# Will this change to a Trainium2 kernel pass its check?

The kernel runs 3 model parts in a row (ditl, santa, persimmon) on the 8 cores of one Trainium2 chip. It is written with Tile and Bass and kept as a source tree under src/, which a build step joins into one file. The check builds it, runs it in the instruction-level simulator with the race detector on, and compares the outputs with a reference. The source before the change passes.

## The change

~~~diff
--- a/src/persimmon/layer.py
+++ b/src/persimmon/layer.py
@@ -34,17 +34,21 @@
 def score(env):
     placed = []
     def step(s, t):
+        if t == 1:
+            placed.append(turns.place(env, env.persimmon, s))
+        if t == 2:
+            placed.pop()()
+            scores.part(env, env.persimmon, s, 0)
+            scores.part(env, env.persimmon, s, 1)
+    return step
+def exponents(env):
+    def step(s, t):
         if t == 0:
-            placed.append(turns.place(env, env.persimmon, s))
-        if t == 1:
-            placed.pop()()
-        for j in ((), (0,), (1, 2))[t]:
-            scores.part(env, env.persimmon, s, j)
+            scores.part(env, env.persimmon, s, 2)
+            softmax.maxima(env, env.persimmon, s)
+        if t == 2:
+            softmax.exponents(env, env.persimmon, s)
     return step
-def maxima(env):
-    softmax.maxima(env, env.persimmon)
-def exponents(env):
-    return lambda s, t: softmax.exponents(env, env.persimmon, s) if t == 0 else None
 def weigh(env):
     softmax.spread(env, env.persimmon)
     def step(s, t):
--- a/src/persimmon/rotate.py
+++ b/src/persimmon/rotate.py
@@ -45,6 +45,8 @@
     nc.vector.wait_ge(s.pe.sem, k2)
     s.dve.up(nc.vector.tensor_copy(m.s9[:, :, 8], ps))
     s.free(s.pe, m.qd, m.newc, c.ident, c.pairs)
+    s.free(s.dve, m.qm, m.s9, *a.banks(0, 2))
+    s.free(s.act, m.qm, *a.banks(0))
     placed = (s.dve.n, s.act.n)
     return lambda: (nc.tensor.wait_ge(s.dve.sem, placed[0]), nc.tensor.wait_ge(s.act.sem, placed[1]))
 
--- a/src/persimmon/scores.py
+++ b/src/persimmon/scores.py
@@ -12,8 +12,6 @@
     n = s.dve.up(nc.vector.tensor_tensor(out=sel, in0=bank.rearrange("p (k n) -> p k n", n=8), in1=c.eight[:].unsqueeze(1).broadcast_to([128, 64, 8]), op=MUL))
     nc.vector.wait_ge(s.dve.sem, n)
     s.dve.up(nc.vector.tensor_reduce(out=m.s9[:, 8 * j : 8 * j + 8, 0:8], in_=sel.rearrange("p (g k) n -> p g k n", g=8), axis=AX, op=ADD))
-    if j == 2:
-        s.free(s.pe, m.qm)
-        s.free(s.dve, m.sel, m.s9, m.qm, c.eight, *a.banks(0, 2))
-        s.free(s.act, m.qm)
+    s.free(s.pe, m.qm)
+    s.free(s.dve, m.sel, m.s9, c.eight, a.psum[j])
 
--- a/src/persimmon/softmax.py
+++ b/src/persimmon/softmax.py
@@ -1,20 +1,21 @@
 from src.common.section import section
 from src.common.types import ACT, AX, MAX, MUL, SUB
 from src.persimmon import config as cfg
-def maxima(env, m):
+def maxima(env, m, s):
     nc = env.nc
     near, turned, best, back = (m.small[:, i, :] for i in range(4))
     dve = lambda s, inst: nc.vector.wait_ge(s.dve.sem, s.dve.up(inst))
-    with section(env, "c_softmax") as s:
-        s.dve.up(nc.vector.memset(near[:, 24:32], 0.0))
-        dve(s, nc.vector.tensor_reduce(out=near[:, 0:24], in_=m.s9[:], axis=AX, op=MAX))
-        dve(s, nc.vector.transpose(turned, near))
-        dve(s, nc.vector.tensor_reduce(out=best[:, 0:2], in_=turned.rearrange("p (n s) -> p n s", n=2), axis=AX, op=MAX))
-        dve(s, nc.vector.tensor_copy(turned.rearrange("p (n s) -> p n s", n=2), best[:, 0:2].unsqueeze(2).broadcast_to([128, 2, 16])))
-        dve(s, nc.vector.transpose(back, turned))
-        s.dve.up(nc.vector.tensor_tensor(out=m.e9[:], in0=m.s9[:], in1=back[:, 0:24].unsqueeze(2).broadcast_to([128, 24, 9]), op=SUB))
-        s.free(s.dve, m.s9, m.small, m.e9)
+    nc.vector.wait_ge(s.dve.sem, s.dve.n)
+    s.dve.up(nc.vector.memset(near[:, 24:32], 0.0))
+    dve(s, nc.vector.tensor_reduce(out=near[:, 0:24], in_=m.s9[:], axis=AX, op=MAX))
+    dve(s, nc.vector.transpose(turned, near))
+    dve(s, nc.vector.tensor_reduce(out=best[:, 0:2], in_=turned.rearrange("p (n s) -> p n s", n=2), axis=AX, op=MAX))
+    dve(s, nc.vector.tensor_copy(turned.rearrange("p (n s) -> p n s", n=2), best[:, 0:2].unsqueeze(2).broadcast_to([128, 2, 16])))
+    dve(s, nc.vector.transpose(back, turned))
+    s.dve.up(nc.vector.tensor_tensor(out=m.e9[:], in0=m.s9[:], in1=back[:, 0:24].unsqueeze(2).broadcast_to([128, 24, 9]), op=SUB))
+    s.free(s.dve, m.s9, m.small, m.e9)
 def exponents(env, m, s):
+    env.nc.scalar.wait_ge(s.dve.sem, s.dve.n)
     s.act.up(env.nc.scalar.activation(m.p9[:], m.e9[:], ACT.Exp, scale=cfg.SCALE))
     s.free(s.act, m.p9, m.e9)
 def spread(env, m):
--- a/src/santa/layer.py
+++ b/src/santa/layer.py
@@ -138,7 +138,6 @@
     with tc.collective(replica_groups=ALL, shared_outs=landing, sems=8) as cc:
         down(env, cc, 0, 0, 2, 1, persimmon.score(env))
         persimmon.load_output(env)
-        persimmon.maxima(env)
         down(env, cc, 1, 0, 1, 2, persimmon.exponents(env))
         down(env, cc, 2, 0, 3, 3, persimmon.weigh(env))
         persimmon.weigh_rest(env)
~~~

## Review

The diff moves work between the steps of persimmon score and exponents, which src/santa/layer.py passes to down. What do the lines around that hunk of src/santa/layer.py show about the order of the calls?

~~~text
$ cat -n src/santa/layer.py | sed -n '95,165p'
95	    for i, (nb, y) in enumerate(zip(nbs, ffn.add_up(env, env.santa, g, nbs, which, b, env.persimmon.work if g else None, go))):
96	        n = len(waits) if wait and i == len(nbs) - 1 else 0
97	        send = lambda cc, nb=nb, y=y, n=n: exchange.to_core_0(env, cc, slot, [env.y1[g][nb][r] for r in range(8)], y, [env.y1[g][k] for k in waits], n)
98	        send(cc) if later is None else later.append(send)
99	def store(env, g, nb):
100	    cols = slice(nb * 512, (nb + 1) * 512)
101	    with exchange.on_core_0(env):
102	        env.nc.sync.dma_start(out=env.outs[1][384 * g : 384 * g + 384, cols].rearrange("(r i) f -> r i f", i=48), in_=env.y1[g][nb])
103	def block_1(env):
104	    tc, m, stream = env.tc, env.santa, env.stream
105	    with tc.collective(replica_groups=ALL, shared_outs=[m.z0[:], m.z1[:], m.z2[:], m.z3[:]], sems=4) as cc:
106	        for i, nb in enumerate(out.ORDER):
107	            down(env, cc, i, 1, nb, i)
108	            ditl.store(env, i)
109	            if i:
110	                persimmon.load_projection(env, i - 1)
111	        ffn.up(env, m, 0, 0, env.b_up)
112	        stream.pause()
113	        ditl.store(env, 4)
114	        add_up(env, None, 1, 1, (0, 2), 1, 6, env.later)
115	def block_0(env):
116	    tc, m, c, stream = env.tc, env.santa, env.persimmon, env.stream
117	    with tc.collective(replica_groups=ALL, shared_outs=[c.hs[:], c.xr[:], env.y1[1][:, :, :, :], m.z0[:]], sems=5) as cc:
118	        ffn.up(env, m, 0, 1, env.b_up)
119	        stream.pause()
120	        ditl.store(env, 5)
121	        persimmon.load_values(env, (0,))
122	        add_up(env, None, 2, 1, (1, 3), 0, 7, env.later)
123	        ffn.up(env, m, 0, 2, env.b_up, persimmon.level(env))
124	        for send in env.later:
125	            send(cc)
126	        stream.pause()
127	        persimmon.norm(env)
128	        persimmon.share(env, cc, 0, 4)
129	        ffn.up(env, m, 0, 3, env.b_up)
130	        stream.pause()
131	        store(env, 1, 0)
132	        store(env, 1, 2)
133	        down(env, cc, 3, 0, 0, 0, persimmon.project(env), persimmon.rotate)
134	        store(env, 1, 1)
135	        store(env, 1, 3)
136	        persimmon.load_values(env, (1, 2))
137	    landing = [m.z1[:], m.z2[:], m.z3[:], c.mixes[:], c.ys[:], env.y1[0][:, :, :, :]]
138	    with tc.collective(replica_groups=ALL, shared_outs=landing, sems=8) as cc:
139	        down(env, cc, 0, 0, 2, 1, persimmon.score(env))
140	        persimmon.load_output(env)
141	        persimmon.maxima(env)
142	        down(env, cc, 1, 0, 1, 2, persimmon.exponents(env))
143	        down(env, cc, 2, 0, 3, 3, persimmon.weigh(env))
144	        persimmon.weigh_rest(env)
145	        persimmon.mix(env, cc, 3)
146	        add_up(env, cc, 4, 0, (0,), 0, 4, wait=False)
147	        add_up(env, cc, 4, 0, (2,), 1, 5, before=(0,))
148	        add_up(env, cc, 5, 0, (1,), 0, 4)
149	        add_up(env, cc, 6, 0, (3,), 1, 5, go=True)
150	        warm.up(env, 5, 3, 0)
151	        persimmon.output(env, cc, 7)
152	        store(env, 0, 0)
153	        store(env, 0, 2)
154	        stream.pause()
155	        store(env, 0, 1)
156	        store(env, 0, 3)
157	        stream.close()
158	        persimmon.finish(env)
~~~

In block_0, score and exponents are passed to two calls of down and maxima is called between them, but those lines did not show down itself. Where in src are down, the step callback and the section helpers defined and used?

~~~text
$ grep -rnE 'def (down|section|step|place|part|free|up|banks|with_section|stage)\b|step\(|between\(|def down|turns\.|scores\.|softmax\.' src
src/ditl/weights.py:12:def up(env, js):
src/ditl/weights.py:16:def down(env, js):
src/ditl/ffn.py:8:def up(env, m):
src/ditl/ffn.py:31:def down(env, m):
src/ditl/qkv.py:71:def free(env, m, s, xs, banks):
src/common/norm.py:33:    step(nc.vector.tensor_copy(w[:, at + 2 : at + 4], bank[:, 0:2]))
src/common/norm.py:35:    step(nc.vector.scalar_tensor_tensor(out=neg, in0=mean, scalar=mean, in1=mean2, op0=MUL, op1=SUB))
src/common/warm.py:11:def up(env, n, bank, which=0):
src/common/section.py:6:    def up(self, inst, by=1):
src/common/section.py:15:    def free(self, count, *tensors, at=None):
src/common/section.py:18:def section(env, name, which=0):
src/common/arena.py:12:    def place(self, name, shape, dtype, at):
src/common/arena.py:25:    def banks(self, *which):
src/santa/layer.py:86:def down(env, cc, slot, g, nb, i, between=None, then=None):
src/santa/attention.py:74:                    step(at)
src/santa/attention.py:75:            a.rest.step(i)
src/santa/weights.py:8:def up(env, js):
src/santa/weights.py:11:def down(env, js):
src/santa/ffn.py:32:def up(env, m, g, part, bias, between=None):
src/santa/ffn.py:45:                between(s)
src/santa/ffn.py:51:def down(env, m, g, nb, i, between=None):
src/santa/ffn.py:64:                between(s, t)
src/santa/qkv.py:44:    def step(self, i):
src/persimmon/layer.py:32:    turns.run(env, env.persimmon)
src/persimmon/layer.py:36:    def step(s, t):
src/persimmon/layer.py:38:            placed.append(turns.place(env, env.persimmon, s))
src/persimmon/layer.py:42:            scores.part(env, env.persimmon, s, j)
src/persimmon/layer.py:45:    softmax.maxima(env, env.persimmon)
src/persimmon/layer.py:47:    return lambda s, t: softmax.exponents(env, env.persimmon, s) if t == 0 else None
src/persimmon/layer.py:49:    softmax.spread(env, env.persimmon)
src/persimmon/layer.py:50:    def step(s, t):
src/persimmon/values.py:22:def part(env, m, s, j):
src/persimmon/scores.py:2:def part(env, m, s, j):
src/persimmon/rotate.py:33:def place(env, m, s):
src/build.py:181:    def place(name):
~~~

The grep placed down at line 51 of src/santa/ffn.py, where line 64 runs between(s, t), and place at line 33 of src/persimmon/rotate.py. At which t, on which engines and on which banks does down emit its work around that callback?

~~~text
$ cat -n src/santa/ffn.py | sed -n '1,72p'
1	from src.common.groups import Groups
2	from src.common.section import section
3	from src.common.types import ACT, ADD
4	from src.santa import config as cfg
5	FIRST, SECOND = [*range(0, 5), *range(8, 13)], [*range(5, 8), *range(13, 16)]
6	def moving(m, g, k):
7	    if not g:
8	        return m.h2s0[:, :, k, :]
9	    return m.h2s1a[:, :, FIRST.index(k), :] if k in FIRST else m.h2s1b[:, :, SECOND.index(k), :]
10	def tokens(m, g):
11	    return (m.h2s1a, m.h2s1b) if g else (m.h2s0,)
12	def up_first(env, m, bias):
13	    nc, a = env.nc, env.arena
14	    ws = [env.stream.get(f"b_up{j}") for j in range(4)]
15	    with section(env, "b_up1", 0) as s:
16	        for ks in (FIRST, SECOND):
17	            for n in range(4):
18	                for k in ks:
19	                    last = nc.tensor.matmul(a.bank(4 + n)[:, 0:384], ws[k // 4][:, k % 4, n * 128 : (n + 1) * 128], moving(m, 1, k), start=k == FIRST[0], stop=k == SECOND[-1])
20	                if ks is SECOND:
21	                    nc.scalar.wait_ge(s.pe.sem, s.pe.up(last))
22	                    s.act.up(gelu(env, m, s, 1, n, a.bank(4 + n), bias))
23	                    s.free(s.act, *a.banks(4 + n))
24	                    if n % 2:
25	                        s.free(s.act, getattr(m, f"hid1{n // 2}"))
26	        env.stream.go(nc.tensor)
27	        s.free(s.pe, m.h2s1a, m.h2s1b, *ws)
28	        s.free(s.act, m.cols)
29	def gelu(env, m, s, g, n, bank, bias):
30	    out = getattr(m, f"hid{g}{n // 2}")[:, n % 2, :].rearrange("p (t s i) -> p s t i", t=3, s=8)
31	    return env.nc.scalar.activation(out, bank[:, 0:384].rearrange("p (s t i) -> p s t i", s=8, t=3), ACT.Gelu_apprx_tanh, bias=m.cols[:, bias + n : bias + n + 1])
32	def up(env, m, g, part, bias, between=None):
33	    nc, a = env.nc, env.arena
34	    ws = [env.stream.get(f"b_up{j}") for j in range(4)]
35	    with section(env, f"b_up{g}{part}", part % 2) as s:
36	        groups = Groups(env, s, (4, 5))
37	        for n in (2 * part, 2 * part + 1):
38	            def matmuls(bank):
39	                for k in range(cfg.KT):
40	                    last = nc.tensor.matmul(bank[:, 0:384], ws[k // 4][:, k % 4, n * 128 : (n + 1) * 128], moving(m, g, k), start=k == 0, stop=k == cfg.KT - 1)
41	                return last
42	            groups.run(matmuls, (nc.scalar, s.act, lambda bank: [gelu(env, m, s, g, n, bank, bias)]))
43	            s.free(s.act, a.psum[4 + n % 2])
44	            if between and n % 2 == 0:
45	                between(s)
46	        if g == 0 and part == 3:
47	            nc.scalar.preload_act_table(ACT.Exp)
48	        env.stream.go(nc.tensor)
49	        s.free(s.pe, *tokens(m, g), *ws)
50	        s.free(s.act, getattr(m, f"hid{g}{part}"), m.cols)
51	def down(env, m, g, nb, i, between=None):
52	    nc, a, hids = env.nc, env.arena, [getattr(m, f"hid{g}{i}") for i in range(4)]
53	    part = getattr(m, f"part{g}{nb % (4, 3)[g]}")
54	    ws = [env.stream.get(f"b_down{j}") for j in range(4)]
55	    with section(env, f"b_down{g}{nb}", i % 2) as s:
56	        groups = Groups(env, s, (6, 7) if i % 2 == 0 else (7, 6))
57	        for t in range(3):
58	            def matmuls(bank):
59	                for k in range(cfg.HID):
60	                    last = nc.tensor.matmul(bank, hids[k // 2][:, k % 2, t * 128 : (t + 1) * 128], ws[k // 2][:, k % 2, nb * 512 : (nb + 1) * 512], start=k == 0, stop=k == cfg.HID - 1)
61	                return last
62	            groups.run(matmuls, (nc.scalar, s.act, lambda bank: [nc.scalar.copy(part[:, t, :], bank)]))
63	            if between:
64	                between(s, t)
65	            s.free(s.act, a.psum[groups.banks[t % 2]])
66	        env.stream.go(nc.tensor)
67	        s.free(s.pe, *hids, *ws)
68	        s.free(s.act, part)
69	    return part
70	def add_up(env, m, g, nbs, which, b, stats=None, go=False):
71	    nc, a, pair = env.nc, env.arena, nbs[0] % 2
72	    fold, ps, cols = env.consts.fold[:].rearrange("p t f -> p (t f)"), a.bank(b), slice(512 * pair, 512 * pair + 512)
~~~

The grep placed place at line 33 of src/persimmon/rotate.py, the file of the second hunk. Which tiles, banks and waits does place use, and which tiles did it leave to part to free?

~~~text
$ cat -n src/persimmon/rotate.py | sed -n '1,56p'
1	from src.common.section import section
2	from src.common.types import ADD, AX, BF16, MUL, POW
3	from src.persimmon import config as cfg
4	def run(env, m):
5	    nc, c, n = env.nc, env.consts, cfg.ROPE
6	    v, rot, t2 = m.qkv[:], m.rot[:], m.t2[:]
7	    coef = lambda t, w: t[:].unsqueeze(2).broadcast_to([48, 2, 4, w])
8	    dve, tt = lambda s, inst: nc.vector.wait_ge(s.dve.sem, s.dve.up(inst)), nc.vector.tensor_tensor
9	    ss, r, dot = m.ss[:, 0:8], m.ss[:, 8:16], m.ss[:, 16:20]
10	    by_head = lambda ap: ap.rearrange("p i h d -> p (i h) d")
11	    with section(env, "c_rotate") as s:
12	        dve(s, tt(out=t2, in0=v, in1=v, op=MUL))
13	        dve(s, nc.vector.tensor_reduce(out=ss, in_=by_head(t2), axis=AX, op=ADD))
14	        k = s.dve.up(nc.vector.tensor_scalar(out=ss, in0=ss, scalar1=1.0 / cfg.DH, scalar2=cfg.EPS, op0=MUL, op1=ADD))
15	        nc.gpsimd.wait_ge(s.dve.sem, k)
16	        s.pool.up(nc.gpsimd.tensor_tensor(out=r, in0=ss, in1=c.minus_half[0:48].broadcast_to([48, 8]), op=POW))
17	        s.dve.up(tt(out=rot, in0=v, in1=coef(m.cf, 64), op=MUL))
18	        s.dve.up(tt(out=t2[:, :, :, 0:n], in0=v[:, :, :, n : 2 * n], in1=coef(m.sf, 2 * n)[:, :, :, 0:n], op=MUL))
19	        dve(s, tt(out=t2[:, :, :, n : 2 * n], in0=v[:, :, :, 0:n], in1=coef(m.sf, 2 * n)[:, :, :, n : 2 * n], op=MUL))
20	        dve(s, tt(out=rot[:, :, :, 0 : 2 * n], in0=rot[:, :, :, 0 : 2 * n], in1=t2[:, :, :, 0 : 2 * n], op=ADD))
21	        nc.vector.wait_ge(s.pool.sem, s.pool.n)
22	        q4 = rot[:, 0].unsqueeze(2).broadcast_to([48, 4, 2, 64])
23	        s.dve.up(tt(out=m.qd[:], in0=q4, in1=r[:, 0:4].unsqueeze(2).unsqueeze(3).broadcast_to([48, 4, 2, 64]), op=MUL))
24	        dve(s, tt(out=t2[:, 0], in0=rot[:, 0], in1=rot[:, 1], op=MUL))
25	        dve(s, nc.vector.tensor_reduce(out=dot, in_=t2[:, 0], axis=AX, op=ADD))
26	        dve(s, tt(out=dot, in0=dot, in1=r[:, 0:4], op=MUL))
27	        dve(s, tt(out=dot, in0=dot, in1=r[:, 4:8], op=MUL))
28	        shape = [48, 2, 4, 16]
29	        wide = c.parity[:].unsqueeze(2).unsqueeze(3).broadcast_to(shape)
30	        s.dve.up(tt(out=m.newc[:], in0=dot.unsqueeze(1).unsqueeze(3).broadcast_to(shape), in1=wide, op=MUL))
31	        s.free(s.dve, m.qkv, m.rot, m.t2, m.ss, m.qd, m.newc, m.cf, m.sf, c.parity)
32	        s.free(s.pool, m.ss, c.minus_half)
33	def place(env, m, s):
34	    nc, c, a = env.nc, env.consts, env.arena
35	    t, ps = a.bank(0).bitcast(BF16)[:, 0:192].rearrange("p (h b) -> p h b", h=4), a.bank(2)[:, 0:24]
36	    for h in range(4):
37	        last = nc.tensor.transpose(t[:, h, :], m.qd[:, h].rearrange("p a d -> p (a d)"), c.ident[0:48, 0:48])
38	    k = s.pe.up(last)
39	    k2 = s.pe.up(nc.tensor.matmul(ps, m.newc[:].rearrange("p b h s -> p (b h s)"), c.pairs[:], start=True, stop=True))
40	    for i, (eng, up, copy) in enumerate(((nc.vector, s.dve, nc.vector.tensor_copy), (nc.scalar, s.act, nc.scalar.copy))):
41	        rows = slice(64 * i, 64 * i + 64)
42	        eng.wait_ge(s.pe.sem, k)
43	        out = m.qm[rows, :, i, :].rearrange("p g (b h) -> p g b h", b=2)
44	        up.up(copy(out, t[rows].rearrange("p h (g b) -> p g b h", b=2)))
45	    nc.vector.wait_ge(s.pe.sem, k2)
46	    s.dve.up(nc.vector.tensor_copy(m.s9[:, :, 8], ps))
47	    s.free(s.pe, m.qd, m.newc, c.ident, c.pairs)
48	    placed = (s.dve.n, s.act.n)
49	    return lambda: (nc.tensor.wait_ge(s.dve.sem, placed[0]), nc.tensor.wait_ge(s.act.sem, placed[1]))
~~~

The grep placed the section helpers in src/common/section.py, used through s by place, part, maxima and exponents. How do up and free build the counts and releases?

~~~text
$ cat -n src/common/section.py | sed -n '1,50p'
1	from contextlib import contextmanager
2	ENGINES = ("pe", "act", "dve", "pool", "sp")
3	class Count:
4	    def __init__(self, sem):
5	        self.sem, self.n = sem, 0
6	    def up(self, inst, by=1):
7	        inst.then_inc(self.sem, by)
8	        self.n += by
9	        return self.n
10	class Section:
11	    def __init__(self, sems, done):
12	        self.done = done
13	        for name, sem in zip(ENGINES, sems):
14	            setattr(self, name, Count(sem))
15	    def free(self, count, *tensors, at=None):
16	        self.done.setdefault((count.sem, count.n if at is None else at), []).extend(t[:] for t in tensors)
17	@contextmanager
18	def section(env, name, which=0):
19	    done = {}
20	    s = Section(env.sems[which], done)
21	    with env.tc.tile_critical(name=name, done=done):
22	        yield s
23	        for e in ENGINES:
24	            c = getattr(s, e)
25	            if c.n:
26	                done.setdefault((c.sem, c.n), [])
~~~

The grep placed part at line 2 of src/persimmon/scores.py, where the diff turns the frees under j == 2 into frees for each j and leaves the qm frees of DVE and ACT to place. Which banks and tiles does each part read and write, and with which waits?

~~~text
$ cat -n src/persimmon/scores.py | sed -n '1,20p'
1	from src.common.types import ADD, AX, MUL
2	def part(env, m, s, j):
3	    nc, c, a = env.nc, env.consts, env.arena
4	    kr, bank = env.stream.get(f"c_k{j}"), a.bank(j)
5	    for g in range(8):
6	        for k in range(4):
7	            at = (4 * g + k) * 16
8	            last = nc.tensor.matmul(bank[:, at : at + 16], kr[:, g, k * 128 : (k + 1) * 128], m.qm[:, 8 * j + g].rearrange("p k n -> p (k n)"), start=True, stop=True)
9	    nc.vector.wait_ge(s.pe.sem, s.pe.up(last))
10	    s.free(s.pe, kr)
11	    sel = m.sel[:, 64 * j : 64 * j + 64, :]
12	    n = s.dve.up(nc.vector.tensor_tensor(out=sel, in0=bank.rearrange("p (k n) -> p k n", n=8), in1=c.eight[:].unsqueeze(1).broadcast_to([128, 64, 8]), op=MUL))
13	    nc.vector.wait_ge(s.dve.sem, n)
14	    s.dve.up(nc.vector.tensor_reduce(out=m.s9[:, 8 * j : 8 * j + 8, 0:8], in_=sel.rearrange("p (g k) n -> p g k n", g=8), axis=AX, op=ADD))
15	    if j == 2:
16	        s.free(s.pe, m.qm)
17	        s.free(s.dve, m.sel, m.s9, m.qm, c.eight, *a.banks(0, 2))
18	        s.free(s.act, m.qm)
~~~

section.py lines 15 to 26 build the done map, and scores.py line 4 takes c_k{j} from the stream; those lines did not show whether a section orders its engines at its start. The hazards are the order of c_k2 in the stream, bank sharing, repeated frees, s9 and e9 order, and engine blocking. Where does src define the stream and the banks?

~~~text
$ grep -rnE 'c_k|class Stream|class Groups|def (get|go|pause|load)\b|banks\(|\b(s9|e9|p9|qm|sel|small)\b.*=|b_down|persimmon\.(rotate|score)|c_v' src
src/ditl/layer.py:21:    bias.load(nc.sync, m.brow, [env.ins[name][:] for name in ("ditl_b_o", "ditl_b_down")])
src/ditl/mod.py:5:def load(env, m):
src/ditl/mod.py:51:        s.free(s.pe, z, c.ones, *env.arena.banks(0))
src/ditl/mod.py:52:        s.free(s.dve, m.cols, m.bmod, *env.arena.banks(0))
src/ditl/mod.py:63:        s.free(s.pe, m.z1, m.bgate, c.ones, *a.banks(4, 5))
src/ditl/mod.py:64:        s.free(s.act, out, *a.banks(4, 5))
src/ditl/ln.py:19:        s.free(s.dve, m.x, m.xn, m.work, m.xt, c.power0, *a.banks(0, 2))
src/ditl/ln.py:20:        s.free(s.act, m.xt, *a.banks(2))
src/ditl/ln.py:21:        s.free(s.pe, c.ident, m.xn, *a.banks(0, 2))
src/ditl/attention.py:64:        s.free(s.pe, m.q, m.k, *env.arena.banks(0, 2))
src/ditl/attention.py:65:        s.free(s.dve, m.mx, *env.arena.banks(0, 2))
src/ditl/attention.py:81:        s.free(s.pe, m.q, m.k, m.v, m.pt, m.mw, m.mixq, c.ident, c.ones, c.blocks, *env.arena.banks(0))
src/ditl/attention.py:82:        s.free(s.dve, m.q, m.mw, m.mx, m.rec, m.mixq, c.blocks, *env.arena.banks(6, 7))
src/ditl/attention.py:83:        s.free(s.dve, *env.arena.banks(0, 2), at=max(p.read))
src/ditl/attention.py:84:        s.free(s.act, m.pt, *env.arena.banks(4, 5), at=max(p.freed))
src/ditl/attention.py:85:        s.free(s.act, *env.arena.banks(6, 7))
src/ditl/ffn.py:26:                s.free(s.act, *a.banks(4 + j % 4))
src/ditl/ffn.py:54:        s.free(s.dve, m.tmp, m.x1, m.gate1, m.y, work, *a.banks(0, 5))
src/ditl/qkv.py:5:def load(env, m):
src/ditl/qkv.py:40:        s.free(s.pe, w, m.z0, m.sh, m.b3, c.ones, *a.banks(6))
src/ditl/qkv.py:41:        s.free(s.dve, w, m.sh, m.cols, m.bm1, m.wf, m.qkb, m.vrow, *a.banks(6))
src/ditl/qkv.py:60:            s.free(up, (m.q, m.k)[i], *self.env.arena.banks(b))
src/ditl/qkv.py:70:        s.free(s.act, m.v, *self.env.arena.banks(b))
src/ditl/qkv.py:72:    s.free(s.pe, m.wf, xs, m.vrow, env.consts.ones, *env.arena.banks(*banks))
src/ditl/out.py:27:        s.free(s.dve, m.tmp, m.x, m.x1, m.gate0, m.work, *a.banks(0, 6))
src/ditl/out.py:32:        s.free(s.pe, m.xn, c.ident, c.ones, c.blocks, *a.banks(2, 7))
src/ditl/out.py:33:        s.free(s.dve, m.x1, m.xn, m.work, m.cols, m.h2, c.power1, *a.banks(2))
src/ditl/out.py:34:        s.free(s.act, m.h2, m.cols, *a.banks(2, 3))
src/common/warm.py:17:        s.free(s.pe, c.ones, c.blocks, *env.arena.banks(bank))
src/common/bias.py:1:def load(eng, rows, vectors):
src/common/arena.py:25:    def banks(self, *which):
src/common/groups.py:1:class Groups:
src/common/stream.py:6:class Stream:
src/common/stream.py:20:    def pause(self):
src/common/stream.py:27:    def go(self, engine):
src/common/stream.py:29:    def load(self, name, shape, srcs, slot):
src/common/stream.py:39:    def get(self, name):
src/common/columns.py:5:    def load(self, eng, name, vector):
src/santa/layer.py:8:def load(env):
src/santa/layer.py:133:        down(env, cc, 3, 0, 0, 0, persimmon.project(env), persimmon.rotate)
(96 lines in all)
~~~

The grep pointed to the Stream class in src/common/stream.py, lines 6 to 39, but did not show the queue order or the persimmon users of the tiles. What guards a slot against reload?

~~~text
$ cat -n src/common/stream.py | sed -n '1,60p'
1	from src.common.types import BF16, KB
2	SLOT = 8 * KB
3	SLOTS = 12
4	RING = 104 * KB
5	CACHE = 80 * KB
6	class Stream:
7	    def __init__(self, env):
8	        self.env, self.loads = env, {}
9	        self.sems = [env.tc.alloc_semaphore(f"slot{i}") for i in range(SLOTS + 3)]
10	        self.gate, self.held = env.tc.alloc_semaphore("gate"), 0
11	        self.paused = env.tc.alloc_semaphore("paused")
12	    def behind(self, *sources):
13	        sp = self.env.nc.sync
14	        with self.env.tc.tile_critical(name="behind", done={(self.paused, 1): [t[:] for t in sources]}):
15	            sp.clobber_nop([sp.lower_ap(t[:]) for t in sources])
16	            sp.nop().then_inc(self.paused, 1)
17	    def sent(self, source):
18	        self.held += 1
19	        self.behind(source)
20	    def pause(self):
21	        self.held += 1
22	        with self.env.tc.tile_critical(name="pause", done={(self.paused, 1): []}):
23	            self.env.nc.sync.wait_ge(self.gate, self.held)
24	            self.env.nc.sync.nop().then_inc(self.paused, 1)
25	    def close(self):
26	        self.behind(*{t.name: t for t in self.loads.values()}.values())
27	    def go(self, engine):
28	        engine.nop().then_inc(self.gate, 1)
29	    def load(self, name, shape, srcs, slot):
30	        at = RING + slot * SLOT if slot < SLOTS else CACHE + (slot - SLOTS) * SLOT
31	        t = self.env.arena.place(f"w_{name}", shape, BF16, at)
32	        parts, done, sem = srcs(t), {}, self.sems[slot]
33	        with self.env.tc.tile_critical(name=f"load_{name}", done=done):
34	            for view, src in parts:
35	                self.env.nc.sync.dma_start(out=view, in_=src).then_inc(sem, 16)
36	            done[(sem, 16 * len(parts))] = [t[:]]
37	        self.loads[name] = t
38	        return t
39	    def get(self, name):
40	        return self.loads[name]
~~~

The Stream class lies in src/common/stream.py, whose loads are requested by name from elsewhere. Where are the c_k pieces and the down weights listed, and with which slots?

~~~text
$ grep -rnE '"c_|b_down|b_down\{|stream\.(load|take|plan)|SLOTS|PLAN|schedule|Stream\(' src
src/ditl/layer.py:21:    bias.load(nc.sync, m.brow, [env.ins[name][:] for name in ("ditl_b_o", "ditl_b_down")])
src/ditl/weights.py:4:    env.stream.load(f"a_mod{part}", [128, cols.stop - cols.start], lambda t: [(t[:], env.ins["ditl_w_mod"][:, cols])], slot=(0, 6)[part])
src/ditl/weights.py:7:        env.stream.load(f"a_{name}{j}", [128, 4, 1024], lambda t, j=j: [(t[:], tiled(env.ins[f"ditl_w_{name}"], 4 * j, 4))], slot=slots[j])
src/ditl/weights.py:9:    env.stream.load("a_qkv", [128, 3, 8, 128], lambda t: [(t[:, i], env.ins[f"ditl_w_{n}"].rearrange("(p k) c -> p k c", k=8)) for i, n in enumerate("qkv")], slot=2)
src/ditl/weights.py:15:        env.stream.load(f"a_up{j}", [128, 8, 512], lambda t, part=part: [(t[:], tiled(env.ins["ditl_w_up"], 0, 8, part))], slot=(10, 11, 0, 1, 2, 3, 4, 5)[j])
src/main.py:6:from src import schedule
src/main.py:21:        stack.enter_context(tc.manual_schedule(engines={engines.PE, engines.DVE, engines.Pool, engines.SP}))
src/main.py:23:        env.stream = Stream(env)
src/main.py:24:        schedule.run(env)
src/common/stream.py:3:SLOTS = 12
src/common/stream.py:9:        self.sems = [env.tc.alloc_semaphore(f"slot{i}") for i in range(SLOTS + 3)]
src/common/stream.py:30:        at = RING + slot * SLOT if slot < SLOTS else CACHE + (slot - SLOTS) * SLOT
src/santa/plan.py:4:SLOTS = [A + (100 + 8 * i) * KB for i in range(12)]
src/santa/plan.py:36:    **{f"po1{i}": ([128, 3, 512], BF16, SLOTS[5 + i // 2] + i % 2 * 3 * KB) for i in range(4)},
src/santa/plan.py:38:    **{f"zo{g}{i}": ([128, 3, 512], BF16, SLOTS[8 + 2 * g + i // 2] + i % 2 * 3 * KB) for g in range(2) for i in range(4)},
src/santa/plan.py:50:    **{f"part1{i}": ([128, 3, 512], BF16, (A + 20 * KB, SLOTS[11], SLOTS[11] + 3 * KB)[i]) for i in range(3)},
src/santa/plan.py:55:    **{f"yo{i}": ([128, 512], BF16, SLOTS[i]) for i in range(4)},
src/santa/weights.py:3:    ins, load, shape = env.ins, env.stream.load, dict(p=128, k=8)
src/santa/weights.py:7:    env.stream.load("b_o", [128, 2, 2048], lambda t: [(t[:], tiled(env.ins["santa_w_o"], 0, 2))], slot=7)
src/santa/weights.py:10:        env.stream.load(f"b_up{j}", [128, 4, 1024], lambda t, j=j: [(t[:], tiled(env.ins["santa_w_up"], 4 * j, 4))], slot=j)
src/santa/weights.py:13:        env.stream.load(f"b_down{j}", [128, 2, 2048], lambda t, j=j: [(t[:], tiled(env.ins["santa_w_down"], 2 * j, 2))], slot=4 + j)
src/santa/ffn.py:54:    ws = [env.stream.get(f"b_down{j}") for j in range(4)]
src/santa/ffn.py:55:    with section(env, f"b_down{g}{nb}", i % 2) as s:
src/santa/out.py:6:    halves = [env.ins[name][h : h + 1024] for name in ("santa_b_o", "santa_b_down") for h in (0, 1024)]
src/persimmon/proj.py:5:    wq, wk, wv = (env.stream.get(f"c_w{n}") for n in "qkv")
src/persimmon/values.py:23:    nc, o, v = env.nc, env.arena.bank(1), env.stream.get(f"c_v{j}")
src/persimmon/values.py:34:    with section(env, "c_values", 1) as s:
src/persimmon/ln.py:14:    with section(env, "c_ln") as s:
src/persimmon/weights.py:4:        env.stream.load(f"c_k{j}", [128, 8, 512], lambda t, j=j: [(t[:], w[:, 8 * j : 8 * j + 8, :])], slot=12 + j)
src/persimmon/weights.py:8:        env.stream.load(f"c_v{j}", [128, 8, 512], lambda t, j=j: [(t[:], w[:, 8 * j : 8 * j + 8, :])], slot=8 + j)
src/persimmon/weights.py:11:    env.stream.load(f"c_w{n}", [128, 16, 256], lambda t: [(t[:], env.ins[f"persimmon_w_{n}"].rearrange("(p k) c -> p k c", k=16))], slot=9 + i)
src/persimmon/weights.py:13:    env.stream.load("c_o", [128, 16, 256], lambda t: [(t[:], env.ins["persimmon_w_o"].rearrange("(k p) c -> p k c", p=128))], slot=11)
src/persimmon/scores.py:4:    kr, bank = env.stream.get(f"c_k{j}"), a.bank(j)
src/persimmon/rotate.py:11:    with section(env, "c_rotate") as s:
src/persimmon/softmax.py:8:    with section(env, "c_softmax") as s:
src/persimmon/softmax.py:22:    with section(env, "c_spread") as s:
src/persimmon/out.py:7:    nc, a, w = env.nc, env.arena, env.stream.get("c_o")
src/persimmon/out.py:9:    with section(env, "c_out") as s:
src/persimmon/keys.py:6:    with section(env, "c_keys", which) as s:
src/persimmon/keys.py:9:            kr = env.stream.get(f"c_k{n // 4}")
~~~

stream.py line 30 with weights.py line 4 of src/persimmon puts c_k2 in slot 14 at CACHE plus 16 KB, which is 96 KB; get takes no ticket; pause and behind hold the sync queue that issues the loads, and go raises the gate that pause waits for. Where are the persimmon tiles qm, sel, s9, small and e9 placed?

~~~text
$ grep -rnE 'KB|\(\[[0-9]+,' src/persimmon
src/persimmon/plan.py:1:from src.common.types import BF16, F32, KB
src/persimmon/plan.py:2:A = 4 * KB
src/persimmon/plan.py:3:T = A + 196 * KB
src/persimmon/plan.py:5:    "xn": ([128, 1024], BF16, A + 34 * KB),
src/persimmon/plan.py:6:    "h": ([128, 16, 48], BF16, A + 38 * KB),
src/persimmon/plan.py:7:    "hs": ([128, 16, 48], BF16, A + 40 * KB),
src/persimmon/plan.py:8:    "t": ([128, 768], F32, A),
src/persimmon/plan.py:9:    "qkv": ([48, 2, 4, 64], F32, A),
src/persimmon/plan.py:10:    "qd": ([48, 4, 2, 64], BF16, A + 3 * KB),
src/persimmon/plan.py:11:    "v": ([48, 4, 64], BF16, A + 39 * KB + 512),
src/persimmon/plan.py:12:    "rot": ([48, 2, 4, 64], F32, A + 26 * KB),
src/persimmon/plan.py:13:    "t2": ([48, 2, 4, 64], F32, A + 10 * KB),
src/persimmon/plan.py:14:    "sel": ([128, 192, 8], F32, A + 40 * KB),
src/persimmon/plan.py:15:    "px": ([128, 24, 9, 8], BF16, A + 46 * KB),
src/persimmon/plan.py:16:    "rec": ([128, 192], F32, A + 50 * KB),
src/persimmon/plan.py:17:    "u": ([128, 192], BF16, A + 51 * KB),
src/persimmon/plan.py:18:    "vp": ([64, 192], F32, A + 34 * KB),
src/persimmon/plan.py:19:    "mixes": ([128, 8, 2, 48], BF16, A + 36 * KB + 512),
src/persimmon/plan.py:20:    "ys": ([48, 8, 256], BF16, A + 20 * KB),
src/persimmon/plan.py:21:    "bias": ([48, 3, 256], BF16, T),
src/persimmon/plan.py:22:    "base": ([48, 256], F32, T + 1536),
src/persimmon/plan.py:23:    "xr": ([48, 256], BF16, T + 2560),
src/persimmon/plan.py:24:    "bo": ([48, 256], BF16, T + 3072),
src/persimmon/plan.py:25:    "y": ([48, 256], BF16, T + 2560),
src/persimmon/plan.py:26:    "qm": ([128, 24, 2, 8], BF16, T + 4096),
src/persimmon/plan.py:27:    "s9": ([128, 24, 9], F32, T + 4864),
src/persimmon/plan.py:28:    "p9": ([128, 24, 9], BF16, T + 5728),
src/persimmon/plan.py:29:    "e9": ([128, 24, 9], F32, A + 34 * KB + 768),
src/persimmon/plan.py:30:    "small": ([128, 4, 32], F32, A + 35 * KB + 608),
src/persimmon/plan.py:31:    "mix": ([128, 2, 48], BF16, A + 9 * KB + 256),
src/persimmon/plan.py:32:    "gb": ([128, 2, 16], BF16, A + 9 * KB + 448),
src/persimmon/plan.py:33:    "gains": ([48, 2, 64], BF16, A + 9 * KB + 512),
src/persimmon/plan.py:34:    "angle": ([48, 2, 16], BF16, A + 9 * KB + 768),
src/persimmon/plan.py:35:    "cf": ([48, 2, 64], F32, T + 3584),
src/persimmon/plan.py:36:    "sf": ([48, 2, 32], F32, A + 8 * KB + 512),
src/persimmon/plan.py:37:    "work": ([128, 32], F32, A + 8 * KB + 768),
src/persimmon/plan.py:38:    "power": ([128, 2], F32, T + 6912 + 160),
src/persimmon/plan.py:39:    "ss": ([48, 24], F32, A + 9 * KB),
src/persimmon/plan.py:40:    "newc": ([48, 2, 4, 16], F32, T + 6176),
src/persimmon/ln.py:21:        wide = lambda i: m.gb[:, i, :].unsqueeze(2).broadcast_to([128, 16, 48])
(52 lines in all)
~~~

The third grep showed tile offsets of santa in src/santa/plan.py. Where do the part0 tiles, the z tiles and the hid0 tiles lie, and can one share bytes with the persimmon tiles which now live longer?

~~~text
$ cat -n src/santa/plan.py | sed -n '1,62p'
1	from src.common.types import BF16, F32, KB
2	A = 4 * KB
3	T = A + 196 * KB
4	SLOTS = [A + (100 + 8 * i) * KB for i in range(12)]
5	TABLE = {
6	    "wf": ([128, 8, 512], BF16, A + 44 * KB),
7	    "ga": ([128, 2, 2, 8], BF16, A + 58 * KB + 512),
8	    "ga32": ([128, 2, 2, 8], F32, A + 58 * KB + 576),
9	    "fold": ([128, 2, 256], F32, A + 59 * KB),
10	    "rows": ([44, 128], BF16, A + 43 * KB),
11	    "cols": ([128, 44], F32, T + 6688),
12	    "bias": ([128, 4], F32, T + 6880),
13	    "work": ([128, 64], F32, A + 8 * KB),
14	    "brow": ([128, 1024], BF16, A),
15	    "xn": ([128, 1024], BF16, A + 6 * KB),
16	    "xt": ([128, 2, 8, 48], BF16, A + 40 * KB),
17	    "xs0": ([128, 8, 8, 48], BF16, A + 12 * KB),
18	    "xs1": ([128, 8, 8, 48], BF16, A + 18 * KB),
19	    "kv": ([128, 2, 96], BF16, A + 42 * KB),
20	    "kvs": ([128, 8, 2, 96], BF16, A + 64 * KB),
21	    "q": ([128, 2, 768], BF16, A + 28 * KB),
22	    "kt": ([128, 768], BF16, A + 31 * KB),
23	    "vt": ([128, 768], BF16, A + 32 * KB + 512),
24	    "v": ([128, 6, 128], BF16, A + 34 * KB),
25	    "p": ([128, 3, 768], BF16, A + 18 * KB),
26	    "pt": ([128, 2, 768], BF16, A + 24 * KB),
27	    "mixq": ([128, 2, 128], BF16, A + 52 * KB),
28	    "nm": ([128, 12], F32, A + 52 * KB + 512),
29	    "sums": ([128, 12], F32, A + 52 * KB + 576),
30	    "rec": ([128, 12], F32, A + 52 * KB + 640),
31	    "mix0": ([128, 2, 384], BF16, A + 3 * KB + 512),
32	    "mix1": ([128, 2, 384], BF16, A + 2 * KB),
33	    "pairs32": ([128, 128], F32, A + 27 * KB),
34	    "pairs16": ([128, 128], BF16, A + 27 * KB + 512),
35	    "zeros": ([1, 128], BF16, A + 27 * KB + 768),
36	    **{f"po1{i}": ([128, 3, 512], BF16, SLOTS[5 + i // 2] + i % 2 * 3 * KB) for i in range(4)},
37	    **{f"po0{i}": ([128, 3, 512], BF16, A + (18, 21, 28, 31)[i] * KB) for i in range(4)},
38	    **{f"zo{g}{i}": ([128, 3, 512], BF16, SLOTS[8 + 2 * g + i // 2] + i % 2 * 3 * KB) for g in range(2) for i in range(4)},
39	    "x11": ([128, 1024], F32, A + 12 * KB),
40	    "x10": ([128, 1024], F32, A + 16 * KB),
41	    "xn21": ([128, 1024], BF16, A + 36 * KB),
42	    "xn20": ([128, 1024], BF16, A + 2 * KB),
43	    "h21a": ([128, 10, 48], BF16, A + 24 * KB),
44	    "h21b": ([128, 6, 48], BF16, A + 24 * KB + 960),
45	    "h20": ([128, 16, 48], BF16, A + 25 * KB + 512),
46	    "h2s1a": ([128, 8, 10, 48], BF16, A + 40 * KB),
47	    "h2s1b": ([128, 8, 6, 48], BF16, A + 47 * KB + 512),
48	    "h2s0": ([128, 8, 16, 48], BF16, A + 52 * KB),
49	    **{f"hid{g}{i}": ([128, 2, 384], BF16, A + (28 + 6 * g) * KB + 1536 * i) for g in range(2) for i in range(4)},
50	    **{f"part1{i}": ([128, 3, 512], BF16, (A + 20 * KB, SLOTS[11], SLOTS[11] + 3 * KB)[i]) for i in range(3)},
51	    **{f"part0{i}": ([128, 3, 512], BF16, A + (52 + 3 * i) * KB) for i in range(4)},
52	    **{f"z{i}": ([128, 3, 512], BF16, A + (64 + 3 * i) * KB) for i in range(4)},
53	    "ya": ([128, 512], BF16, A + 5 * KB),
54	    "yb": ([128, 512], BF16, A + 6 * KB),
55	    **{f"yo{i}": ([128, 512], BF16, SLOTS[i]) for i in range(4)},
56	}
~~~

The sections hand a done map with repeated tensors to tile_critical, and groups pass their banks to the down loop. How does tile_critical in the library treat several done entries for one tensor?

~~~text
$ grep -rnE 'tile_critical|done\b.*(dict|setdefault|items)' lib/concourse
(library or docs, not printed)
~~~

The hits for tile_critical did not show its rule for repeated done entries. ffn.py line 65 already frees one bank at t 0 and t 2 under two act counts. The plans showed no new overlap among listed persimmon and santa tiles. Does the check agree that the moved work is ordered?

## Verdict

1. The change puts place at t 1 and parts 0 and 1 at t 2 of b_down02. Part 2 and the maxima go into b_down01 at t 0, and the exponents move there from t 0 to t 2; section c_softmax disappears.
2. Bank 0 and qm: placed holds the DVE and ACT counts, and the tensor engine waits on both before part 0. Part 2 reads qm in a later section; place now frees qm on both writers.
3. s9 and e9: maxima first waits for s.dve.n, which covers part 2's reduce. ACT waits for s.dve.n at t 2, after the e9 write; nothing raises the DVE count between.
4. Engine order: DVE waits on part 2's matmuls at t 0, and ACT waits on DVE at t 2. No printed wait points back, so no cycle is seen. Groups was not opened.
5. Memory: e9 ends at A+35K+608 where small starts; small ends at A+36K+96, below mixes at A+36K+512. hid0 ends at A+34K; sel (A+40K to 46K) lies below part0 (from A+52K). c_k2 is at 96K to 104K, up to RING.
6. Semaphores: b_down01 uses set 0 and c_spread follows on set 0; both now count on its DVE semaphore, each with a Count of its own. The clearing rule was not read; this stays open, likely handled by Tile.
7. Repeated frees weigh most: bank, s9, sel and qm get several counts. Line 65 of ffn.py frees one bank twice in passing code, so the later count likely holds. That rule too stays open. On balance it passes.

Forecast: passes.

## The check

~~~text
tile_stack_ditl_santa_persimmon.py: 50 modules, 2044 lines
Relative error of output 0 in the simulator: 2.409e-03
Relative error of output 1 in the simulator: 4.862e-03
Relative error of output 2 in the simulator: 5.117e-03
1 passed
~~~

## What the pass rests on

The check answered that the changed kernel passes, with all three outputs compared. The diff puts the e9 write on the vector engine and the exponent read on the scalar engine of one section. Does taking away the scalar wait between them make the race detector report e9?

The wait in exponents of src/persimmon/softmax.py makes the scalar engine wait for the vector engine's subtraction into e9 before the Exp activation reads e9. Both now sit in the one section b_down01, where ordering is written by hand. The scalar copies at t 1 and t 2 wait on the down matmuls of the tensor engine, and no printed line makes that engine wait for the maxima. Without the wait, the read of e9 is unordered with its write, so a data race on e9 should be reported.

~~~diff
--- a/src/persimmon/softmax.py
+++ b/src/persimmon/softmax.py
@@ -15,7 +15,6 @@
     s.dve.up(nc.vector.tensor_tensor(out=m.e9[:], in0=m.s9[:], in1=back[:, 0:24].unsqueeze(2).broadcast_to([128, 24, 9]), op=SUB))
     s.free(s.dve, m.s9, m.small, m.e9)
 def exponents(env, m, s):
-    env.nc.scalar.wait_ge(s.dve.sem, s.dve.n)
     s.act.up(env.nc.scalar.activation(m.p9[:], m.e9[:], ACT.Exp, scale=cfg.SCALE))
     s.free(s.act, m.p9, m.e9)
 def spread(env, m):
~~~

The build should succeed and the run should stop with a RaceCondition on e9 between the vector subtraction and the scalar Exp activation in section b_down01. An uninitialized-read message on e9 is the less likely form.

~~~text
tile_stack_ditl_santa_persimmon.py: 50 modules, 2043 lines
E   concourse.bass_interp.WorkerRaceCondition: Worker process crashed during simulation: 1 (exit code 1), 2 (exit code 1), 3 (exit code 1), 4 (exit code 1), 5 (exit code 1), 6 (exit code 1), 7 (exit code 1), 8 (exit code 1)
E   Worker 1 raised bass_rust.RaceCondition: Single-core race (core 0)
E   READ(timed_kernel/c_e9_2149) without proper synchronization with prior op WRITE(timed_kernel/c_e9_2149) which is DVE instruction #325, but this READ is only synchronized with DVE instructions through #312.
E   Prior Instruction I-5484 : DVE TensorTensor wait:S[dve0]>=165 out=[dt.float32@timed_kernel/c_e9_2149_set:[[216, 128], [1, 216]]] in=[dt.float32@timed_kernel/c_s9_2147_set:[[216, 128], [1, 216]], dt.float32@timed_kernel/c_small_2150_set+96:[[128, 128], [1, 24], [0, 9]]] op=AluOpType.subtract  update:S[dve0]++1 layer=timed_kernel
E   Current Instruction I-5506 : ACT Activation wait:S[pe0]>=143 out=[dt.bfloat16@timed_kernel/c_p9_2148_set:[[216, 128], [1, 216]]] in=[dt.float32@timed_kernel/c_e9_2149_set:[[216, 128], [1, 216]], 0, 0.125, 0] func=ActivationFunctionType.Exp  update:S[act0]++1 layer=timed_kernel
E   Prior WRITE AP: PhysicalAccessPattern(ap=[[216, 128], [1, 216]], offset=0, dtype=dt.float32, dynamic_ap_info=None, memref='timed_kernel/c_e9_2149', memsetref='timed_kernel/c_e9_2149_set', shape_register=None, bass_ap=None)
E   Current READ AP: PhysicalAccessPattern(ap=[[216, 128], [1, 216]], offset=0, dtype=dt.float32, dynamic_ap_info=None, memref='timed_kernel/c_e9_2149', memsetref='timed_kernel/c_e9_2149_set', shape_register=None, bass_ap=None)
E   Shadow view of prior WRITE:2739
E   Shadow view of current READ:2739
E   Prior Instruction Traceback:
E     File "test_sim_stack_ditl_santa_persimmon.py", line 1161, in test_tile_stack_ditl_santa_persimmon
E       _rtest()
E     File "test_sim_stack_ditl_santa_persimmon.py", line 867, in test_tile_stack_ditl_santa_persimmon
E       _ret = tile_stack_ditl_santa_persimmon_kernel(tc, ins, outs)
E     File "src/main.py:24, in tile_stack_ditl_santa_persimmon_kernel
E       schedule__run(env)
E     File "src/schedule.py:10, in schedule__run
E       santa_layer__block_0(env)
E     File "src/santa/layer.py:141, in santa_layer__block_0
E       santa_layer__down(env, cc, 1, 0, 1, 2, persimmon_layer__exponents(env))
E     File "src/santa/layer.py:88, in santa_layer__down
E       part = santa_ffn__down(env, m, g, nb, i, between)
E     File "src/santa/ffn.py:64, in santa_ffn__down
E       between(s, t)
E     File "src/persimmon/layer.py:48, in step
E       persimmon_softmax__maxima(env, env.persimmon, s)
E     File "src/persimmon/softmax.py:15, in persimmon_softmax__maxima
E       s.dve.up(nc.vector.tensor_tensor(out=m.e9[:], in0=m.s9[:], in1=back[:, 0:24].unsqueeze(2).broadcast_to([128, 24, 9]), op=common_types__SUB))
E   Current Instruction Traceback:
E     File "test_sim_stack_ditl_santa_persimmon.py", line 1161, in test_tile_stack_ditl_santa_persimmon
E       _rtest()
E     File "test_sim_stack_ditl_santa_persimmon.py", line 867, in test_tile_stack_ditl_santa_persimmon
E       _ret = tile_stack_ditl_santa_persimmon_kernel(tc, ins, outs)
E     File "src/main.py:24, in tile_stack_ditl_santa_persimmon_kernel
E       schedule__run(env)
E     File "src/schedule.py:10, in schedule__run
E       santa_layer__block_0(env)
E     File "src/santa/layer.py:141, in santa_layer__block_0
E       santa_layer__down(env, cc, 1, 0, 1, 2, persimmon_layer__exponents(env))
E     File "src/santa/layer.py:88, in santa_layer__down
...
E     File "src/persimmon/softmax.py:18, in persimmon_softmax__exponents
E       s.act.up(env.nc.scalar.activation(m.p9[:], m.e9[:], common_types__ACT.Exp, scale=persimmon_config__SCALE))
E   caused by RuntimeError: in instruction I-5506: OpDebugInfo(OpDebugInfoData { op_name: None, tensorizer_id: None, filename: Some("tile_stack_ditl_santa_persimmon.py"), lineno: Some(1218), bass_funcname: Some("persimmon_softmax__exponents"), kernel_name: Some("test_tile_stack_ditl_santa_persimmon:timed_kernel"), 
E   (The other workers' errors are in this exception's `raised`, and on stderr.)
1 failed
~~~

## Why

In the changed src/persimmon/softmax.py, the vector engine writes e9 in maxima and the scalar engine reads it in exponents, both inside section b_down01. By 02-tile.md, Tile adds no waits between the instructions of a tile_critical body. The scalar wait on s.dve.sem at s.dve.n orders the read. The changed kernel passed; with that wait alone removed, the run ended in RaceCondition on c_e9: the Exp read was synchronized with DVE instructions through #312, the write was #325. The runs do not isolate the moved placing, the repeated frees or the reuse of semaphore set 0. For e9, the source before the change held with write and read in separate sections and no scalar wait on s.dve.sem in exponents; inside one section, it held with that wait and raced without it.

Read before the verdict: src/santa/layer.py:95-165, src/santa/ffn.py:1-72, src/persimmon/rotate.py:1-56, src/common/section.py:1-50, src/persimmon/scores.py:1-20, src/common/stream.py:1-60, src/santa/plan.py:1-62.
